# Will this change to a Trainium2 kernel pass its check?

The kernel runs 3 model parts in a row (electra, cnx2, lstm) on the 8 cores of one Trainium2 chip. It is written with Tile and Bass and kept as a source tree under src/, which a build step joins into one file. The check builds it, runs it in the instruction-level simulator with the race detector on, and compares the outputs with a reference. The source before the change passes.

## The change

~~~diff
--- a/src/cnx2/layer.py
+++ b/src/cnx2/layer.py
@@ -16,13 +16,13 @@
         prepare.fold_up(env, s, b)
         if b == 0:
             prepare.diagonals(env, s, 1, 0, 2)
-        load(2, h_mail[1])
-        if b == 0:
+        load(2 if b == 0 else 1, h_mail[1])
+        if b == 1:
             s.need(env.nc.gpsimd, "c_hall1")
             leave.share(env, s)
         ffn.up(env, s, b)
         response.share(env, s, b, z_mail)
-        load(2 if b == 0 else 5, z_mail)
+        load(2 if b == 0 else 6, z_mail)
         if b == 0:
             prepare.diagonals(env, s, 1, 2, 4)
         response.scale(env, s)
--- a/src/electra/rows.py
+++ b/src/electra/rows.py
@@ -7,7 +7,7 @@
 from src.electra.config import D, EPS, HEADS, KEEP
 Act = mybir.ActivationFunctionType
 HALF = D // 2
-def between(env, s, loads):
+def between(env, s):
     nc, a, vec, x1, pool = env.nc, env.arena, env.arena["e_vec"], env.arena["e_x1"], s.pool
     columns.turn(env, s, "e_stage", 16, (0, 1), "col_a")
     edge_masks(env, s)
@@ -15,7 +15,6 @@
     s.note("e_x1", (pool, pool(nc.gpsimd.tensor_tensor(out=x1[:], in0=a["e_res"][:], in1=vec[:, 0, :], op=Op.add))))
     pool(nc.gpsimd.tensor_tensor(out=a["e_bias"][:], in0=vec[:, 2, :], in1=vec[:, 3, :], op=Op.add))
     s.done(pool, pool.n, "e_res", "e_bias")
-    env.stream.issue_pool(s, loads)
     prepare.cols(env, s, 0, (0, 1))
     prepare.diagonals(env, s, 0, 0, 3)
 def normalize(env, s, parts, residual):
--- a/src/schedule.py
+++ b/src/schedule.py
@@ -27,9 +27,10 @@
     issue(s, eloads.residual(env) + thin[0:12])
     qkv.run(env, s)
     attend.run(env, s)
-    rows.between(env, s, lloads.w_back(env, "pool")[12:24])
+    rows.between(env, s)
     issue(s, down[1:] + cloads.weights(env, 0) + thin[24:] + lloads.initial(env), gate=s.board["e_mixR"][0])
     marks = rows.mix_out(env, s)
+    env.stream.issue_pool(s, lloads.w_back(env, "pool")[12:24])
     hid = ffn.up(env, s, marks)
     cprep.cols(env, s, 1, (2, 0))
     prepare.initial(env, s, (2, 1))
~~~

## Review

The diff moves env.stream.issue_pool from src/electra/rows.py to src/schedule.py after rows.mix_out, and alters load counts and the leave.share step in src/cnx2/layer.py. Starting from the schedule hunk: in what order do the stages, loads and queue issues stand around the moved call?

~~~text
$ cat -n src/schedule.py | sed -n '1,70p'
1	from src.cnx2 import layer as cnx2
2	from src.cnx2 import loads as cloads
3	from src.cnx2 import prepare as cprep
4	from src.common import columns, constants, exchange
5	from src.common.lines import section
6	from src.common.map import place
7	from src.electra import attend, ffn, leave, qkv, rows
8	from src.electra import loads as eloads
9	from src.lstm import layer as lstm
10	from src.lstm import loads as lloads
11	from src.lstm import prepare
12	from src.lstm import rows as lrows
13	def electra(env, s):
14	    issue = env.stream.issue
15	    x, small = eloads.first(env)
16	    issue(s, x)
17	    issue(s, small, queue=env.nc.scalar)
18	    constants.build(env, s, 3072)
19	    exchange.hello(env, s)
20	    env.read_core_index("pool")
21	    env.stream.issue_pool(s, eloads.rows(env), columns.loads(env, "e_stage", eloads.vectors(env)), cloads.small(env, 0), cloads.small(env, 1), lloads.state(env))
22	    down = eloads.third(env)
23	    env.stream.hold(env.nc.sync, "e_wv")
24	    issue(s, eloads.second(env) + down[0:1])
25	    env.read_core_index("sp")
26	    wide, thin = lloads.w_in(env), lloads.w_back(env)
27	    issue(s, eloads.residual(env) + thin[0:12])
28	    qkv.run(env, s)
29	    attend.run(env, s)
30	    rows.between(env, s, lloads.w_back(env, "pool")[12:24])
31	    issue(s, down[1:] + cloads.weights(env, 0) + thin[24:] + lloads.initial(env), gate=s.board["e_mixR"][0])
32	    marks = rows.mix_out(env, s)
33	    hid = ffn.up(env, s, marks)
34	    cprep.cols(env, s, 1, (2, 0))
35	    prepare.initial(env, s, (2, 1))
36	    cprep.diagonals(env, s, 0, 3, 7)
37	    leave.turn(env, s, ffn.down(env, s, hid))
38	    return cloads.weights(env, 1) + wide + lloads.mlp_small(env) + lloads.mlp(env)
39	def run(env):
40	    place(env.arena)
41	    constants.identity(env)
42	    with section(env, "main") as s:
43	        left = electra(env, s)
44	        cnx2.run(env, s, left)
45	        posts = lstm.run(env, s, left)
46	        banks = [b[:] for b in env.arena.banks]
47	        for line in (s.pe, s.act, s.dve):
48	            s.done(line, line.n, *banks)
49	    leave.store(env)
50	    lrows.store(env)
51	    for p in posts:
52	        p.store()
~~~

src/schedule.py line 30 passes w_back 12:24 to rows.between, whose issue_pool at rows.py line 18 came before line 31's gated issue and mix_out; the new call follows mix_out. From that call in the diff: where is issue_pool defined and called, with its module's other parts?

~~~text
$ grep -rnE 'issue_pool|def (issue|hold|load|share|need|done|free|place|w_back|mix_out|wait|note|w_in|weights|small)\b|h_mail|z_mail|c_hall' src
src/electra/rows.py:18:    env.stream.issue_pool(s, loads)
src/electra/rows.py:34:def mix_out(env, s):
src/electra/leave.py:30:def share(env, s):
src/cnx2/layer.py:5:    h_mail, y_mail = ([Mail(env, f"c_{n}{h}") for h in range(2)] for n in "hy")
src/cnx2/layer.py:6:    z_mail = Mail(env, "c_z")
src/cnx2/layer.py:7:    def load(n, mail):
src/cnx2/layer.py:12:        conv.share(env, s, h_mail)
src/cnx2/layer.py:19:        load(2, h_mail[1])
src/cnx2/layer.py:21:            s.need(env.nc.gpsimd, "c_hall1")
src/cnx2/layer.py:24:        response.share(env, s, b, z_mail)
src/cnx2/layer.py:25:        load(2 if b == 0 else 5, z_mail)
src/cnx2/layer.py:36:        m = h_mail[h].send(env, env.arena["y1all"][:, h, :, :], env.arena["c_y1"][:, h, :], "repeat", "R p f -> S p R f")
src/cnx2/layer.py:37:        s.note(f"y1all{h}", (h_mail[h].arrived, m))
src/cnx2/layer.py:38:        h_mail[h].close(s, [f"c_hall{h}", "y1all"], [f"c_h{h}", "c_y1"])
src/cnx2/layer.py:40:    z_mail.close(s, ["c_sizes"], ["c_ssq"])
src/cnx2/response.py:7:def share(env, s, b, mail):
src/cnx2/plan.py:16:MAIL = [("c_hall0", (128, 8, HK * OWN), BF16), ("c_hall1", (128, 8, HK * OWN), BF16)]
src/cnx2/conv.py:65:def share(env, s, mails):
src/cnx2/conv.py:68:        m = mails[h].send(env, env.arena[f"c_hall{h}"][:], env.arena[f"c_h{h}"][:], "repeat", "R p f -> S p R f")
src/cnx2/conv.py:69:        s.note(f"c_hall{h}", (mails[h].arrived, m))
src/cnx2/ffn.py:15:    hall = [a[f"c_hall{h}"][:].rearrange("p r (k t) -> p r k t", k=HK) for h in range(2)]
src/cnx2/ffn.py:22:    s.need(nc.tensor, "c_hall0")
src/cnx2/ffn.py:25:    s.need(nc.tensor, "c_hall1")
src/cnx2/ffn.py:37:    s.done(pe, pe.n, "c_hall0", "c_hall1", f"c_wup{b}")
src/cnx2/loads.py:3:def small(env, b):
src/cnx2/loads.py:7:def weights(env, b):
src/schedule.py:21:    env.stream.issue_pool(s, eloads.rows(env), columns.loads(env, "e_stage", eloads.vectors(env)), cloads.small(env, 0), cloads.small(env, 1), lloads.state(env))
src/common/lines.py:9:    def hold(self, engine, mark):
src/common/lines.py:15:    def done(self, line, mark, *names):
src/common/lines.py:22:    def note(self, name, *marks):
src/common/lines.py:24:    def need(self, engine, *names):
src/common/stream.py:10:    def issue(self, s, loads, queue=None, gate=None):
src/common/stream.py:20:    def issue_pool(self, s, *groups):
src/common/stream.py:30:    def hold(self, engine, *names, first=None):
src/common/map.py:6:def place(a):
src/lstm/recur.py:50:    def share(self, i):
src/lstm/post.py:11:    def note(self, key, line, m):
src/lstm/post.py:13:    def need(self, engine, *keys):
src/lstm/loads.py:12:def w_in(env):
src/lstm/loads.py:15:def w_back(env, queue="sp"):
(42 lines in all)
~~~

The grep put issue_pool at src/common/stream.py line 20, beside issue at 10 and hold at 30. From that name: what waits does issue_pool place on gpsimd, how does a load queue's semaphore count, and does hold depend on the order of issue?

~~~text
$ cat -n src/common/stream.py | sed -n '1,60p'
1	RING = 12
2	LOADED = 16
3	class Load:
4	    def __init__(self, name, dst, src):
5	        self.name, self.dst, self.src = name, dst, src
6	class Stream:
7	    def __init__(self, env):
8	        self.env, self.at, self.own, self.here = env, 0, 0, {}
9	        self.ring = [env.tc.alloc_semaphore(f"load{i}") for i in range(RING)]
10	    def issue(self, s, loads, queue=None, gate=None):
11	        eng = queue or self.env.nc.sync
12	        if gate and loads:
13	            gate[0].hold(eng, gate[1])
14	        for load in loads:
15	            slot, turn = self.at % RING, self.at // RING
16	            self.at += 1
17	            if turn:
18	                eng.wait_ge(self.ring[slot], LOADED * turn)
19	            self.start(s, eng, load, self.ring[slot], LOADED * (turn + 1))
20	    def issue_pool(self, s, *groups):
21	        for group in groups:
22	            self.own += 1
23	            sem = self.env.tc.alloc_semaphore(f"pload{self.own}")
24	            for load in group:
25	                self.start(s, self.env.nc.gpsimd, load, sem, LOADED * len(group))
26	    def start(self, s, eng, load, sem, count):
27	        eng.dma_start(out=load.dst, in_=load.src).then_inc(sem, LOADED)
28	        self.here.setdefault(load.name, {})[sem.num] = (sem, count)
29	        s.done_at.setdefault((sem, count), []).append(self.env.arena[load.name][:])
30	    def hold(self, engine, *names, first=None):
31	        for name in names:
32	            for sem, count in [*self.here[name].values()][:first]:
33	                engine.wait_ge(sem, count)
~~~

The grep put load at line 7 of src/cnx2/layer.py, with calls at lines 19 and 25 and the need of c_hall1 at line 21. From the diff's first hunk: what does load take from left, which semaphore gates it, and where does leave.share stand against the mail sends?

~~~text
$ cat -n src/cnx2/layer.py | sed -n '1,50p'
1	from src.cnx2 import conv, ffn, finish, prepare, response
2	from src.common.exchange import Mail
3	from src.electra import leave
4	def run(env, s, loads):
5	    h_mail, y_mail = ([Mail(env, f"c_{n}{h}") for h in range(2)] for n in "hy")
6	    z_mail = Mail(env, "c_z")
7	    def load(n, mail):
8	        env.stream.issue(s, [loads.pop(0) for _ in range(min(n, len(loads)))], gate=(mail.arrived, mail.arrived.n))
9	    s.meet(env.nc.scalar, env.nc.vector)
10	    for b in range(2):
11	        conv.norm(env, s, conv.conv(env, s, b, lambda k: k % 4 if b == 0 else k))
12	        conv.share(env, s, h_mail)
13	        if b == 0:
14	            finish.enter(env, s)
15	        finish.residual(env, s, b)
16	        prepare.fold_up(env, s, b)
17	        if b == 0:
18	            prepare.diagonals(env, s, 1, 0, 2)
19	        load(2, h_mail[1])
20	        if b == 0:
21	            s.need(env.nc.gpsimd, "c_hall1")
22	            leave.share(env, s)
23	        ffn.up(env, s, b)
24	        response.share(env, s, b, z_mail)
25	        load(2 if b == 0 else 5, z_mail)
26	        if b == 0:
27	            prepare.diagonals(env, s, 1, 2, 4)
28	        response.scale(env, s)
29	        ffn.down(env, s, b, y_mail)
30	        if b == 0:
31	            prepare.diagonals(env, s, 1, 4, 7)
32	        finish.add(env, s, b == 1)
33	        load(4 if b == 0 else 0, y_mail[1])
34	    for h in range(2):
35	        s.need(env.nc.gpsimd, f"c_y1{h}")
36	        m = h_mail[h].send(env, env.arena["y1all"][:, h, :, :], env.arena["c_y1"][:, h, :], "repeat", "R p f -> S p R f")
37	        s.note(f"y1all{h}", (h_mail[h].arrived, m))
38	        h_mail[h].close(s, [f"c_hall{h}", "y1all"], [f"c_h{h}", "c_y1"])
39	        y_mail[h].close(s, ["c_recv"], ["c_send"])
40	    z_mail.close(s, ["c_sizes"], ["c_ssq"])
~~~

stream.py lines 20-25 give each pool group one semaphore of its own and no wait of its own; layer.py lines 19-25 show the moved load and leave.share, whose b == 0 use becomes b == 1. From leave.share in the diff: what tile does it send, when must it be done, and what does it read?

~~~text
$ cat -n src/electra/leave.py | sed -n '1,60p'
1	from concourse import mybir
2	from concourse.alu_op_type import AluOpType as Op
3	from src.common.exchange import Mail
4	from src.common.heat import heat, transpose
5	from src.electra.config import A_ROWS, B_ROWS, HALO, KEEP, WIN
6	Act = mybir.ActivationFunctionType
7	def turn(env, s, marks):
8	    nc, a, ident, col, pe, act, dve, xb = env.nc, env.arena, env.arena["ident"], env.arena["col_a"], s.pe, s.act, s.dve, env.arena["c_xb"]
9	    heat(env, s.take((1, 0)), 5)
10	    for k in range(4):
11	        bank = (1 + k // 2, k % 2)
12	        ps = s.take(bank)[:, 0:WIN]
13	        dve.hold(nc.tensor, marks[k])
14	        m = pe(transpose(env, ps, a["e_nx"][0:WIN, 128 * k:128 * k + 128], ident[0:WIN, 0:WIN]))
15	        if k % 2:
16	            pe.hold(nc.scalar, m)
17	            s.give(bank, act, act(nc.scalar.activation(xb[:, k, :], ps, Act.Identity, bias=col[:, 12 + k:13 + k], scale=col[:, 8 + k:9 + k])))
18	        else:
19	            pe.hold(nc.vector, m)
20	            s.give(bank, dve, dve(nc.vector.tensor_scalar(out=xb[:, k, :], in0=ps, scalar1=col[:, 8 + k:9 + k], scalar2=col[:, 12 + k:13 + k], op0=Op.mult, op1=Op.add)))
21	    act.hold(nc.vector, act.n)
22	    dve.hold(nc.vector, dve.n)
23	    s.need(nc.vector, "edge")
24	    for i, edge in enumerate((slice(0, HALO), slice(WIN - HALO, WIN))):
25	        dve(nc.vector.tensor_scalar(out=xb[:, 0:4, edge], in0=xb[:, 0:4, edge], scalar1=a["edge"][:, i:i + 1], scalar2=None, op0=Op.mult))
26	    s.note("c_xb", (dve, dve.n))
27	    s.done(pe, pe.n, "e_nx")
28	    s.done(act, act.n, "col_a")
29	    s.done(dve, dve.n, "col_a")
30	def share(env, s):
31	    a, mail = env.arena, Mail(env, "e_y0")
32	    s.need(env.nc.gpsimd, "e_y0")
33	    mail.send(env, a["e_y0all"][:], a["e_y0"][:], "repeat", "R p f -> S p R f")
34	    mail.close(s, ["e_y0all"], ["e_y0"])
35	def store(env):
36	    nc, a, y = env.nc, env.arena, env.outs[0]
37	    al = a["e_y0all"]
38	    nc.sync.dma_start(out=y[256:640, :].rearrange("(r p) d -> p r d", p=B_ROWS), in_=al[HALO:HALO + B_ROWS, :, :])
39	    nc.sync.dma_start(out=y[0:256, :].rearrange("(r p) d -> p r d", p=A_ROWS), in_=al[WIN:KEEP, :, :])
~~~

The function place of src/common/map.py is called at src/schedule.py line 40 and placed by the first grep at map.py line 6. From that name: at what offsets do the tiles of the w_back destination and of leave.share lie, and which tiles share their bytes?

~~~text
$ cat -n src/common/map.py | sed -n '1,60p'
1	from src.cnx2 import plan as cnx2
2	from src.common import constants
3	from src.common.arena import TOTAL
4	from src.electra import plan as electra
5	from src.lstm import plan as lstm
6	def place(a):
7	    small = a.stack(0, constants.PLAN + cnx2.CONSTS + cnx2.SHARED + lstm.CONSTS)
8	    weights = a.stack(small, electra.WEIGHTS)
9	    assert a.stack(small, lstm.MLP + lstm.POST_ROWS) <= weights
10	    kept = a.stack(weights, electra.KEPT + cnx2.MAIL + cnx2.KEPT)
11	    state = a.stack(kept, lstm.STATE)
12	    bridge = a.stack(state, electra.CONSTS + electra.BRIDGE)
13	    work = max(a.stack(bridge, electra.FRONT), a.stack(bridge, electra.BACK), a.stack(state, cnx2.WORK))
14	    cweights = a.stack(work, cnx2.WEIGHTS)
15	    assert a.stack(work, lstm.POST) <= cweights
16	    end = a.stack(cweights, lstm.RECUR + lstm.STORED)
17	    assert end <= TOTAL
~~~

leave.py lines 30-34 open a new Mail named e_y0 and send e_y0 into e_y0all; map.py lines 10-17 stack regions without tile names. stream.py line 32's [:first] slice makes hold depend on issue order where first is passed. Which holds pass first, and where are e_y0, e_y0all and the w_back tile used?

~~~text
$ grep -rnE 'stream\.hold|first=|e_y0|w_back|w_in|l_wb|l_wi|l_w|class Mail|class Lines|class Section|STATE =|RECUR =|BACK =|WORK =|KEPT =|WEIGHTS =|BRIDGE =|e_res|e_bias' src
src/electra/rows.py:14:    env.stream.hold(nc.gpsimd, "e_res", "e_vec")
src/electra/rows.py:15:    s.note("e_x1", (pool, pool(nc.gpsimd.tensor_tensor(out=x1[:], in0=a["e_res"][:], in1=vec[:, 0, :], op=Op.add))))
src/electra/rows.py:16:    pool(nc.gpsimd.tensor_tensor(out=a["e_bias"][:], in0=vec[:, 2, :], in1=vec[:, 3, :], op=Op.add))
src/electra/rows.py:17:    s.done(pool, pool.n, "e_res", "e_bias")
src/electra/rows.py:38:    env.stream.hold(nc.tensor, "e_wo")
src/electra/rows.py:50:    s.note("e_x1", (pool, pool(nc.gpsimd.tensor_tensor(out=x1[:], in0=x1[:], in1=a["e_bias"][:], op=Op.add))))
src/electra/plan.py:3:WEIGHTS = [
src/electra/plan.py:11:    ("e_res", (KEEP, D), BF16), ("e_stage", (16, 128), BF16), ("col_a", (128, 16), F32),
src/electra/plan.py:13:BRIDGE = [
src/electra/plan.py:14:    ("e_mixT", (64, 648), BF16), ("e_mixR", (64, HEADS, KEEP), BF16), ("e_x1", (KEEP, D), F32), ("e_bias", (KEEP, D), F32), ("e_mv", (KEEP, 8), F32),
src/electra/plan.py:20:BACK = [
src/electra/plan.py:24:KEPT = [("e_y0", (KEEP, D), BF16), ("e_y0all", (KEEP, HEADS, D), BF16)]
src/electra/leave.py:31:    a, mail = env.arena, Mail(env, "e_y0")
src/electra/leave.py:32:    s.need(env.nc.gpsimd, "e_y0")
src/electra/leave.py:33:    mail.send(env, a["e_y0all"][:], a["e_y0"][:], "repeat", "R p f -> S p R f")
src/electra/leave.py:34:    mail.close(s, ["e_y0all"], ["e_y0"])
src/electra/leave.py:37:    al = a["e_y0all"]
src/electra/ffn.py:31:    env.stream.hold(nc.tensor, "e_brow", "e_wup")
src/electra/ffn.py:53:    env.stream.hold(nc.tensor, "e_wdown")
src/electra/ffn.py:64:    m = pool(nc.gpsimd.tensor_tensor(out=a["e_y0"][:], in0=a["e_nx"][:], in1=vec[:, 4, :], op=Op.mult))
src/electra/ffn.py:66:    s.note("e_y0", (pool, pool(nc.gpsimd.tensor_tensor(out=a["e_y0"][:], in0=a["e_y0"][:], in1=vec[:, 5, :], op=Op.add))))
src/electra/ffn.py:70:    s.done(pool, pool.n, "e_vec", "e_bias", "e_x1", "e_nx", "e_y0")
src/electra/loads.py:24:    x, res, pid = env.ins["electra_x"], env.arena["e_res"], env.pid["sp"]
src/electra/loads.py:25:    return [Load("e_res", res[0:WIN - HALO, :], x[bass.ds(pid * B_ROWS + 253, WIN - HALO), :]),
src/electra/loads.py:26:            Load("e_res", res[WIN - HALO:WIN, :], x[bass.ds((pid * B_ROWS + 304) % 640, HALO), :]),
src/electra/loads.py:27:            Load("e_res", res[WIN:KEEP, :], x[bass.ds(pid * A_ROWS, A_ROWS), :])]
src/electra/qkv.py:8:    pe, act, dve, hold = s.pe, s.act, s.dve, env.stream.hold
src/electra/qkv.py:11:        hold(nc.tensor, "e_x", first=1 if t < 2 else None)
src/cnx2/plan.py:3:WEIGHTS = [(f"c_{n}{b}", s, BF16) for b in range(2) for n, s in (
src/cnx2/plan.py:8:WORK = [
src/cnx2/plan.py:17:KEPT = [("c_y1", (128, 2, HK * OWN), BF16), ("y1all", (128, 2, 8, HK * OWN), BF16), ("y1t", (128, KT, POS), BF16)]
src/cnx2/ffn.py:44:    env.stream.hold(nc.tensor, f"c_wdown{b}")
src/cnx2/prepare.py:20:    env.stream.hold(nc.tensor, f"c_wup{b}")
src/schedule.py:23:    env.stream.hold(env.nc.sync, "e_wv")
src/schedule.py:26:    wide, thin = lloads.w_in(env), lloads.w_back(env)
src/schedule.py:30:    rows.between(env, s, lloads.w_back(env, "pool")[12:24])
src/common/lines.py:11:class Section:
src/common/stream.py:30:    def hold(self, engine, *names, first=None):
src/common/columns.py:13:    env.stream.hold(nc.tensor, stage)
src/common/exchange.py:3:class Mail:
(74 lines in all)
~~~

From w_back and w_in, which the first grep put at lines 12-15 of src/lstm/loads.py: which arena tiles and slices do these loads write, which queue does the "pool" argument select, and what do loads at positions 9 and later in left contain?

~~~text
$ cat -n src/lstm/loads.py | sed -n '1,50p'
1	from concourse import bass
2	from src.common import columns
3	from src.common.stream import Load
4	from src.lstm.config import BATCH, CT, SLOTS, UNITS, V
5	def state(env):
6	    a, ins, u0 = env.arena, env.ins, env.pid["pool"] * UNITS
7	    return [Load("l_h0", a["l_h0"][:], ins["lstm_h0"]),
8	            *[Load("l_c0", a["l_c0"][BATCH * j:BATCH * j + BATCH, :], ins["lstm_c0"][:, bass.ds(u0 + V * j, V)]) for j in range(CT)]]
9	def initial(env):
10	    a, b_in = env.arena, env.ins["lstm_b_in"].rearrange("(g u) -> g u", g=4)[:, bass.ds(env.pid["sp"] * UNITS, UNITS)]
11	    return [Load("l_bin", a["l_bin"][:], b_in.partition_broadcast(128))]
12	def w_in(env):
13	    src = env.ins["lstm_w_in"].rearrange("(k p) (g u) -> p k g u", p=128, g=4)[:, :, :, bass.ds(env.pid["sp"] * UNITS, UNITS)]
14	    return [Load("l_win", env.arena["l_win"][:, 6 * h:6 * h + 6, g, :], src[:, 6 * h:6 * h + 6, g, :]) for g in range(4) for h in range(2)]
15	def w_back(env, queue="sp"):
16	    src = env.ins["lstm_w_back"].rearrange("(r s q) (g u) -> s g r q u", r=8, s=SLOTS, q=16, g=4)[:, :, :, :, bass.ds(env.pid[queue] * UNITS, UNITS)]
17	    return [Load("l_wback", env.arena["l_wback"][:, s, g, :], src[s, g]) for s in range(SLOTS) for g in range(4)]
18	def mlp_small(env):
19	    a, ins = env.arena, env.ins
20	    out = columns.loads(env, "l_stage", [ins[f"lstm_{n}"] for n in ("g_m", "b_m", "b_mup")])
21	    out += [Load("l_bo", a["l_bo"][:], ins["lstm_b_o"].partition_broadcast(128)), Load("l_bmd", a["l_bmd"][:], ins["lstm_b_mdown"].partition_broadcast(128))]
22	    return out
23	def mlp(env):
24	    a, ins = env.arena, env.ins
25	    wo = ins["lstm_w_o"].rearrange("(r s q) c -> s r q c", r=8, s=SLOTS, q=16)
26	    out = [Load("l_wo", a["l_wo"][:, s, :], wo[s]) for s in range(SLOTS)]
27	    up = ins["lstm_w_mup"].rearrange("(k p) c -> p k c", p=128)
28	    out += [Load("l_wmup", a["l_wmup"][:, 3 * h:3 * h + 3, :], up[:, 3 * h:3 * h + 3, :]) for h in range(4)]
29	    down = ins["lstm_w_mdown"].rearrange("(m p) c -> p m c", p=128)
30	    return out + [Load("l_wmdown", a["l_wmdown"][:, m, :], down[:, m, :]) for m in range(3)]
~~~

src/lstm/loads.py lines 15-17 show w_back writes l_wback in slot-and-gate pieces; plan.py line 24 keeps e_y0 and e_y0all in electra.KEPT, and the printed lines show a call passing first only at qkv.py line 11; that output was cut. From lstm.run(env, s, left) at schedule.py line 45: when are the rest of left issued, gated and held?

~~~text
$ cat -n src/lstm/layer.py | sed -n '1,60p'
1	from concourse import mybir
2	from src.common import tables
3	from src.common.exchange import Mail
4	from src.common.heat import heat
5	from src.lstm import prepare, rows
6	from src.lstm.config import GROUP, SLOTS, STEPS
7	from src.lstm.post import Post
8	from src.lstm.recur import Recurrence
9	Act = mybir.ActivationFunctionType
10	PLAN = {
11	    4: ["0.project"], 5: ["0.share_x", "0.stats"], 6: ["0.turn"], 7: ["0.up01"], 8: ["0.up2", "1.project"], 9: ["1.share_x", "0.down", "1.stats"],
12	    10: ["0.share_parts", "1.turn", "0.total"], 11: ["0.share_out", "1.up0"],
13	}
14	HEATS = (4, 4, 4, 4, 3, 4, 3, 2, 2, 2, 3)
15	TAIL = ["2.project", "2.share_x", "1.up12", "1.down", "heat 4", "2.stats", "x 1.share_parts", "2.turn", "2.up", "2.down",
16	        "2.share_parts", "1.total", "1.share_out", "heat 5", "2.total", "2.share_out"]
17	SENDS = ("share_x", "share_parts", "share_out")
18	LOADS = (4, 3, 2, 2, 1, 1, 1)
19	def run(env, s, loads):
20	    mails = {n: Mail(env, f"l_{n}") for n in ("x", "p0", "p1", "o0", "o1", "o2")}
21	    posts, rec = [Post(env, s, g, mails["x"], mails[f"p{g % 2}"], mails[f"o{g}"]) for g in range(3)], Recurrence(env, s)
22	    env.stream.issue(s, [loads.pop(0) for _ in range(5)], gate=s.board["y1all1"][0])
23	    tables.warm(env, s, Act.Sigmoid)
24	    rows.gather(env, s)
25	    for i in range(STEPS):
26	        step(env, s, rec, posts, i)
27	        if i < len(LOADS):
28	            env.stream.issue(s, [loads.pop(0) for _ in range(min(LOADS[i], len(loads)))], gate=(rec.mails[i % 2].arrived, rec.arrived[i + 1]))
29	        if i == 8:
30	            rec.mails[0].arrived.hold(env.nc.sync, rec.arrived[9])
31	    assert not loads
32	    rec.close()
33	    rec.mails[(STEPS - 1) % 2].arrived.hold(env.nc.vector, rec.arrived[STEPS])
34	    posts[2].keep(STEPS - 1)
35	    tables.warm(env, s, Act.Sqrt)
36	    for name in TAIL:
37	        if name.startswith("heat"):
38	            heat(env, s.take((3, 1)), int(name[5:]))
39	        elif name.startswith("x "):
40	            s.need(env.nc.gpsimd, "xall2")
41	            stage(posts, name[2:])
42	        else:
43	            stage(posts, name)
44	    return posts
45	def stage(posts, name):
46	    g, what = name.split(".")
47	    getattr(posts[int(g)], what)()
48	def step(env, s, rec, posts, i):
49	    nc, names = env.nc, PLAN.get(i, [])
50	    if i == 0:
51	        env.stream.hold(nc.tensor, "l_bin", "l_win", "l_wback")
52	        s.need(nc.tensor, "part", "l_start")
53	        rec.bias(0)
54	        rec.gates_h(0, stop=False)
55	        s.need(nc.tensor, "y1t_first0")
56	        rec.gates_x(0, (0, 1, 2, 6, 7, 8))
57	        s.need(nc.tensor, "y1t_first1")
58	        rec.ready = s.pe(rec.gates_x(0, (3, 4, 5, 9, 10, 11), stop=True))
59	        s.need(nc.tensor, "y1t")
60	    else:
~~~

lstm/layer.py line 51 holds l_wback and l_win without first, after all fifteen loads of cnx2 (2+2+4+2+5 before, 2+2+4+1+6 now) and the five of line 22. From Mail in leave.py line 31 and exchange.py line 3: what does send wait on, which engine issues it, and do Mails share semaphores or queue state that order leave.share's send?

~~~text
$ cat -n src/common/exchange.py | sed -n '1,60p'
1	from src.common.lines import Line
2	ARRIVED = 16
3	class Mail:
4	    def __init__(self, env, name):
5	        self.arrived = Line(env.tc, f"{name}_in", ARRIVED, fresh=True)
6	        self.sent = Line(env.tc, f"{name}_out", env.nc.gpsimd.remote_dma_broadcast_local_sem_inc)
7	        env.transfers += [self.arrived, self.sent]
8	    def send(self, env, dst, src, kind, pattern, **sizes):
9	        env.nc.gpsimd.remote_dma_broadcast_einops(dst, src, self.arrived.sem, self.sent.sem, sizes=sizes or None, **{kind: pattern})
10	        self.arrived.n += ARRIVED
11	        self.sent.n += self.sent.step
12	        return self.arrived.n
13	    def close(self, s, dst, src):
14	        s.done(self.arrived, self.arrived.n, *dst)
15	        s.done(self.sent, self.sent.n, *src)
16	def hello(env, s):
17	    a, mail = env.arena, Mail(env, "hello")
18	    s.need(env.nc.gpsimd, "half")
19	    mail.send(env, a["hello"][:].rearrange("p (r f) -> p r f", f=1), a["half"][0:1, 0:1], "repeat", "R p f -> S p R f")
20	    mail.close(s, ["hello"], ["half"])
~~~

exchange.py lines 4-15 show a new pair of Lines per Mail and sends on gpsimd with no wait of their own, so the kernel's explicit waits before a send stand in the calling code. From s.need at layer.py line 21, placed by grep in src/common/lines.py: how do Line, hold, note, need and done treat marks, and does need outlive a later note of the same name?

~~~text
$ cat -n src/common/lines.py | sed -n '1,70p'
1	from contextlib import contextmanager
2	class Line:
3	    def __init__(self, tc, name, step=1, fresh=False):
4	        self.sem, self.step, self.n, self.name = tc.alloc_semaphore(name, fresh=fresh), step, 0, name
5	    def __call__(self, inst):
6	        inst.then_inc(self.sem, self.step)
7	        self.n += self.step
8	        return self.n
9	    def hold(self, engine, mark):
10	        engine.wait_ge(self.sem, mark)
11	class Section:
12	    def __init__(self, env, done):
13	        self.env, self.done_at, self.board, self.credit = env, done, {}, {}
14	        self.pe, self.act, self.dve, self.pool = env.lines
15	    def done(self, line, mark, *names):
16	        whole = [self.env.arena[n][:] if isinstance(n, str) else self.env.arena.pair_of(n) for n in names]
17	        self.done_at.setdefault((line.sem, mark), []).extend(whole)
18	    def close_lines(self):
19	        for line in (*self.env.lines, *self.env.transfers):
20	            if line.n:
21	                self.done_at.setdefault((line.sem, line.n), [])
22	    def note(self, name, *marks):
23	        self.board[name] = marks
24	    def need(self, engine, *names):
25	        for name in names:
26	            for line, mark in self.board[name]:
27	                line.hold(engine, mark)
28	    def meet(self, *engines):
29	        for engine in engines:
30	            for line in self.env.lines:
31	                line.hold(engine, line.n)
32	    def give(self, bank, line, mark):
33	        self.credit[bank] = (line, mark)
34	    def take(self, bank):
35	        if bank in self.credit:
36	            line, mark = self.credit.pop(bank)
37	            line.hold(self.env.nc.tensor, mark)
38	        return self.env.arena.banks[bank[0]][:, bank[1], :]
39	@contextmanager
40	def section(env, name):
41	    done = {}
42	    with env.tc.tile_critical(name=name, done=done):
43	        sec = Section(env, done)
44	        yield sec
45	        sec.close_lines()
~~~

ffn.py lines 22 and 25 put needs of c_hall0 and c_hall1 on the tensor engine; at b == 0 gpsimd loses its own wait on c_hall1 before the z_mail send of response.share. From that call, grep-listed at response.py line 7: what does the send wait on, and which marks connect it to ffn.up's tensor work?

~~~text
$ cat -n src/cnx2/response.py | sed -n '1,50p'
1	from concourse import mybir
2	from concourse.alu_op_type import AluOpType as Op
3	from src.cnx2.config import COL, GRN_EPS, MT
4	from src.common import tables
5	from src.common.heat import heat
6	Act = mybir.ActivationFunctionType
7	def share(env, s, b, mail):
8	    nc, a = env.nc, env.arena
9	    s.need(nc.gpsimd, "c_ssq")
10	    s.note("c_sizes", (mail.arrived, mail.send(env, a["c_sizes"][:], a["c_ssq"][:, 0:MT], "repeat", "R p f -> S p R f")))
11	    tables.warm(env, s, Act.Sqrt)
12	    s.need(nc.scalar, "c_ssq", "tiny")
13	    m = s.act(nc.scalar.activation(a["c_size"][:], a["c_ssq"][:, 0:MT], Act.Sqrt, bias=a["tiny"][:]))
14	    s.act.hold(nc.gpsimd, m)
15	    gs = s.pool(nc.gpsimd.tensor_tensor(out=a["c_gs"][:, 0:MT], in0=a["c_size"][:], in1=a[f"c_col{b}"][:, COL["grn"]:COL["grn"] + MT], op=Op.mult))
16	    s.note("c_gs", (s.pool, gs))
17	    s.done(s.act, m, "c_size", "c_ssq", "tiny")
18	    s.done(s.pool, gs, "c_gs", "c_size", f"c_col{b}")
19	def scale(env, s):
20	    nc, a, pe, act, dve = env.nc, env.arena, s.pe, s.act, s.dve
21	    bank, den, sc, hid = s.take((3, 1)), a["c_den"], a["c_scale"], a["c_hid"]
22	    dve.hold(nc.tensor, dve.n)
23	    heat(env, bank, 6)
24	    s.need(nc.scalar, "c_sizes")
25	    m = act(nc.scalar.activation(a["c_sizes"][:], a["c_sizes"][:], Act.Sqrt, bias=a["tiny"][:]))
26	    act.hold(nc.tensor, m)
27	    m = pe(nc.tensor.matmul(bank[:, 0:24], lhsT=a["mean32"][:], rhs=a["c_sizes"][:].rearrange("p r m -> p (r m)"), start=True, stop=True))
28	    heat(env, s.take((0, 0)), 3)
29	    pe.hold(nc.vector, m)
30	    m = dve(nc.vector.tensor_scalar(out=a["c_junk2"][:], in0=bank[:, 0:24], scalar1=1.0, scalar2=GRN_EPS, op0=Op.mult, op1=Op.add, accum_out=den[:, 0:1]))
31	    s.give((3, 1), dve, m)
32	    dve.hold(nc.vector, m)
33	    m = dve(nc.vector.reciprocal(den[:, 1:2], den[:, 0:1]))
34	    dve.hold(nc.vector, m)
35	    s.need(nc.vector, "c_gs", "c_hid")
36	    m = dve(nc.vector.tensor_scalar(out=sc[:, 0:MT], in0=a["c_gs"][:, 0:MT], scalar1=den[:, 1:2], scalar2=1.0, op0=Op.mult, op1=Op.add))
37	    dve.hold(nc.vector, m)
38	    dve.hold(nc.scalar, m)
39	    s.note("c_hid_0", (dve, dve(nc.vector.tensor_scalar_mul(hid[:, 0, :], hid[:, 0, :], sc[:, 0:1]))))
40	    s.note("c_hid_1", (act, act(nc.scalar.activation(hid[:, 1, :], hid[:, 1, :], Act.Copy, scale=sc[:, 1:2]))))
41	    s.note("c_hid_2", (dve, dve(nc.vector.tensor_scalar_mul(hid[:, 2, :], hid[:, 2, :], sc[:, 2:3]))))
42	    s.done(pe, pe.n, "c_sizes", "mean32")
43	    s.done(act, act.n, "c_hid", "c_scale", "c_sizes")
44	    s.done(dve, dve.n, "c_hid", "c_junk2", "c_den", "c_gs", "c_scale")
~~~

response.py lines 9-10 hold gpsimd for c_ssq before the z send, and lines.py lines 22-27 make need take the latest note; the tensor chain from c_hall1 to c_ssq was not printed. The question left is whether the changed kernel passes.

## Verdict

1. The change issues l_wback pieces 12:24 after mix_out, moves leave.share to b == 1, and gates one load by z_mail instead of h_mail[1].
2. l_wback: stream.py 20-25 gives the group its own semaphore and one total. The slice in line 32 matters only with first, seen at qkv.py 11. lstm/layer.py 51 holds l_wback later, without first. Its placement was not read, so sharing of its bytes stays open; a later write on gpsimd likely adds none.
3. Load counts: 2+2+4+2+5 was 15; 2+2+4+1+6 is 15. lstm/layer.py 22 and 28 therefore pop the same remainder. Between layer.py 19 and 25 stand ffn.up and response.share; c_wdown is held at ffn.py 44, after up's done at 37, so likely in down.
4. e_y0: plan.py 24 and map.py 10 put e_y0 and e_y0all in the kept stack, below cnx2.WORK of line 13. leave.py 31-34 uses a fresh Mail and needs e_y0; store follows the section.
5. c_hall1: at b == 1 gpsimd waits for mark 32 (two sends of 16, exchange.py 10) after its own sends at layer.py 12, so no cycle is seen. The third send follows at layer.py 36.
6. The heaviest risk is the z send at b == 0 without gpsimd's own c_hall1 wait. response.py 9 needs c_ssq, and ffn.py 22-25 holds the tensor engine for both halves. The link to c_ssq was not read, so it is open but likely. The outcome is a pass.

Forecast: passes.

## The check

~~~text
tile_stack_electra_cnx2_lstm.py: 40 modules, 1556 lines
Relative error of output 0 in the simulator: 4.167e-03
Relative error of output 1 in the simulator: 5.171e-03
Relative error of output 2 in the simulator: 6.085e-03
1 passed
~~~

## What the pass rests on

The run passed, which leaves open how the moved l_wback group, pieces 12 to 23 on a semaphore of its own, is kept ahead of its readers. From l_wback in lstm/loads.py line 17 and the hold at lstm/layer.py line 51: which lines place, read or wait for l_wback, and which lines mention pload?

~~~text
$ grep -rnE 'l_wback|pload' src
src/common/stream.py:23:            sem = self.env.tc.alloc_semaphore(f"pload{self.own}")
src/lstm/recur.py:32:        mm = self.gates(i, lambda c: a["l_hT"][:, i, BATCH * c:BATCH * c + BATCH], lambda c: a["l_wback"][:, weight_slot(c), :, :], range(SLOTS), stop=stop)
src/lstm/recur.py:64:        s.done(s.pe, s.pe.n, "l_hT", "l_wback", "l_win", "y1t", "l_bin", "part", "l_h")
src/lstm/layer.py:51:        env.stream.hold(nc.tensor, "l_bin", "l_win", "l_wback")
src/lstm/plan.py:3:RECUR = [("l_win", (128, SLOTS, 4, UNITS), BF16), ("l_wback", (128, SLOTS, 4, UNITS), BF16)]
src/lstm/loads.py:17:    return [Load("l_wback", env.arena["l_wback"][:, s, g, :], src[s, g]) for s in range(SLOTS) for g in range(4)]
~~~

layer.py line 51 is likely where the tensor engine waits for the moved group. From SLOTS in lstm/loads.py line 17, which sets how many pieces w_back yields, and rec.gates_h at lstm/layer.py line 54: what is SLOTS, and where is gates_h defined and called?

~~~text
$ grep -rnE 'SLOTS|gates_h' src/lstm
src/lstm/recur.py:5:from src.lstm.config import BATCH, CT, SLOTS, V, weight_slot
src/lstm/recur.py:19:                                               rhs=w(c)[:, :, V * j:V * j + V], start=start and c == 0, stop=stop and c == SLOTS - 1)
src/lstm/recur.py:25:    def gates_x(self, i, slots=range(SLOTS), stop=False):
src/lstm/recur.py:28:    def gates_h(self, i, stop=True):
src/lstm/recur.py:32:        mm = self.gates(i, lambda c: a["l_hT"][:, i, BATCH * c:BATCH * c + BATCH], lambda c: a["l_wback"][:, weight_slot(c), :, :], range(SLOTS), stop=stop)
src/lstm/config.py:3:SLOTS = 12
src/lstm/layer.py:6:from src.lstm.config import GROUP, SLOTS, STEPS
src/lstm/layer.py:54:        rec.gates_h(0, stop=False)
src/lstm/layer.py:61:        rec.gates_h(i)
src/lstm/layer.py:74:        rec.gates_x(i + 1, range(8, SLOTS))
src/lstm/plan.py:2:from src.lstm.config import BATCH, CT, H, MID, ROWS, SLOTS, STEPS, UNITS, V
src/lstm/plan.py:3:RECUR = [("l_win", (128, SLOTS, 4, UNITS), BF16), ("l_wback", (128, SLOTS, 4, UNITS), BF16)]
src/lstm/plan.py:4:MLP = [("l_wmup", (128, SLOTS, MID), BF16), ("l_wmdown", (128, 3, H), BF16), ("l_wo", (128, SLOTS, UNITS), BF16)]
src/lstm/plan.py:10:    ("l_h0", (BATCH, H), BF16), ("l_h0p", (BATCH, H), BF16), ("l_c0", (128, V), BF16), ("l_hT", (128, STEPS + 1, SLOTS * BATCH), BF16),
src/lstm/plan.py:15:    ("l_y1r", (128, 3, 768), BF16), ("l_tr", (128, SLOTS, ROWS), BF16), ("l_xall", (128, 2, 8, UNITS), BF16), ("l_nT", (128, 2, SLOTS, ROWS), BF16),
src/lstm/prepare.py:3:from src.lstm.config import BATCH, SLOTS, V, weight_slot
src/lstm/prepare.py:7:    h0 = a["l_h0p"][:].rearrange("b (s c) -> b s c", s=SLOTS)
src/lstm/prepare.py:12:    for c in range(SLOTS):
src/lstm/prepare.py:16:    m2 = s.dve(nc.vector.tensor_copy(out=a["l_hT"][:, 0, :], in_=ps[:, 0:SLOTS * BATCH]))
src/lstm/prepare.py:28:    m = fold.bias(env, s, a["l_wmup"], SLOTS, 3, a["l_colb"][:, 12:24], col[:, 24:27], a["l_bmup"][:], (3, 1))
src/lstm/post.py:5:from src.lstm.config import BATCH, EPS, H, ROWS, SLOTS, UNITS, weight_slot
src/lstm/post.py:39:        for c in range(SLOTS):
src/lstm/post.py:40:            mm = nc.tensor.matmul(ps, lhsT=a["l_tr"][:, c, :], rhs=a["l_wo"][:, weight_slot(c), :], start=c == 0, stop=c == SLOTS - 1)
src/lstm/post.py:119:            for k in range(SLOTS):
src/lstm/post.py:122:                mm = nc.tensor.matmul(ps, lhsT=a["l_wmup"][:, k, 128 * m:128 * m + 128], rhs=a["l_nT"][:, self.g % 2, k, :], start=k == 0, stop=k == SLOTS - 1)
src/lstm/loads.py:4:from src.lstm.config import BATCH, CT, SLOTS, UNITS, V
src/lstm/loads.py:16:    src = env.ins["lstm_w_back"].rearrange("(r s q) (g u) -> s g r q u", r=8, s=SLOTS, q=16, g=4)[:, :, :, :, bass.ds(env.pid[queue] * UNITS, UNITS)]
src/lstm/loads.py:17:    return [Load("l_wback", env.arena["l_wback"][:, s, g, :], src[s, g]) for s in range(SLOTS) for g in range(4)]
src/lstm/loads.py:25:    wo = ins["lstm_w_o"].rearrange("(r s q) c -> s r q c", r=8, s=SLOTS, q=16)
src/lstm/loads.py:26:    out = [Load("l_wo", a["l_wo"][:, s, :], wo[s]) for s in range(SLOTS)]
~~~

recur.py line 32 reads l_wback by weight_slot, plan.py line 3 places it in RECUR, and layer.py line 51 is the one hold naming it; pload appears at stream.py line 23 alone. SLOTS is 12, and with four gates g to a slot in lstm/loads.py line 17, pieces 12 to 23 are slots 3 to 5. Does the kernel fail when that hold skips the pool group's semaphore?

The hold at src/lstm/layer.py line 51 makes the tensor engine wait for every semaphore of l_wback before gates_h reads it. The first twelve pieces at src/schedule.py line 27 take all twelve ring slots, so the thirteenth entry is the pool group's semaphore. With first=12 for l_wback that wait alone disappears. Nothing else printed waits for it, so the writes of slots 3 to 5, issued on gpsimd after mix_out, stand unordered against the matmuls of recur.py line 32, and the race detector should report a data race.

~~~diff
--- a/src/lstm/layer.py
+++ b/src/lstm/layer.py
@@ -48,7 +48,8 @@
 def step(env, s, rec, posts, i):
     nc, names = env.nc, PLAN.get(i, [])
     if i == 0:
-        env.stream.hold(nc.tensor, "l_bin", "l_win", "l_wback")
+        env.stream.hold(nc.tensor, "l_bin", "l_win")
+        env.stream.hold(nc.tensor, "l_wback", first=12)
         s.need(nc.tensor, "part", "l_start")
         rec.bias(0)
         rec.gates_h(0, stop=False)
~~~

The check fails with a data race (RaceCondition) on l_wback, between a gpsimd DMA write of slots 3 to 5 and a tensor matmul of gates_h at step 0.

~~~text
tile_stack_electra_cnx2_lstm.py: 40 modules, 1557 lines
E   concourse.bass_interp.WorkerRaceCondition: Worker process crashed during simulation: 1 (exit code 1), 2 (exit code 1), 3 (exit code 1), 4 (exit code 1), 5 (exit code 1), 6 (exit code 1), 8 (exit code 1)
E   Worker 1 raised bass_rust.RaceCondition: Single-core race (core 0)
E   READ(timed_kernel/l_wback_224) without proper synchronization with prior op WRITE(timed_kernel/l_wback_224) that updates pload6 to 16, but this READ only waited on pload6 >= 0. The prior op is SDMA packets on SWDGE queue 0 (qPoolDynamic) engines 0,1,2,3,4,5,6,7 (#30 on engine 0).
E   Prior Instruction I-745 :  PL DMACopy out=[dt.bfloat16@timed_kernel/l_wback_224_set+2304:[[9216, 128], [1, 1], [1, 192]], R64[Pool_bcreg0_lo:Pool_bcreg0_hi]] in=[dt.bfloat16@lstm_w_back_set:R[Pool_tmp_4605][[1179648, 8], [6144, 16], [1, 192]], R64[Pool_bcreg0_lo:Pool_bcreg0_hi]] queue=qPoolDynamic mode=Copy oob_is_err=True cce_op=AluOpType.bypass single_packet=False ant_dge_precooked=False  update:S[pload6]+=16 layer=timed_kernel
E   Current Instruction I-1711 :  PE Matmult out=[dt.float32@pair0_set:[[1024, 32], [1, 192]]] in=[dt.bfloat16@timed_kernel/l_wback_224_set+2304:[[9216, 128], [192, 4], [1, 48]], dt.bfloat16@timed_kernel/l_hT_150_set+32:[[4992, 128], [1, 32]]] start_tensor_calc=False stop_tensor_calc=False tile_size=(128, 32) tile_position=(0, 0)  layer=timed_kernel
E   Prior WRITE AP: PhysicalAccessPattern(ap=[[9216, 128], [1, 1], [1, 192]], offset=2304, dtype=dt.bfloat16, dynamic_ap_info=None, memref='timed_kernel/l_wback_224', memsetref='timed_kernel/l_wback_224_set', shape_register=None, bass_ap=None)
E   Current READ AP: PhysicalAccessPattern(ap=[[9216, 128], [192, 4], [1, 48]], offset=2304, dtype=dt.bfloat16, dynamic_ap_info=None, memref='timed_kernel/l_wback_224', memsetref='timed_kernel/l_wback_224_set', shape_register=None, bass_ap=None)
E   Shadow view of prior WRITE:395
E   Shadow view of current READ:1117
E   Prior Instruction Traceback:
E     File "test_sim_stack_electra_cnx2_lstm.py", line 1161, in test_tile_stack_electra_cnx2_lstm
E       _rtest()
E     File "test_sim_stack_electra_cnx2_lstm.py", line 867, in test_tile_stack_electra_cnx2_lstm
E       _ret = tile_stack_electra_cnx2_lstm_kernel(tc, ins, outs)
E     File "src/main.py:13, in tile_stack_electra_cnx2_lstm_kernel
E       schedule__run(common_env__Env(tc, ins, outs))
E     File "src/schedule.py:44, in schedule__run
E       left = schedule__electra(env, s)
E     File "src/schedule.py:33, in schedule__electra
E       env.stream.issue_pool(s, lstm_loads__w_back(env, "pool")[12:24])
E     File "src/common/stream.py:25, in issue_pool
E       self.start(s, self.env.nc.gpsimd, load, sem, common_stream__LOADED * len(group))
E     File "src/common/stream.py:27, in start
E       eng.dma_start(out=load.dst, in_=load.src).then_inc(sem, common_stream__LOADED)
E   Current Instruction Traceback:
E     File "test_sim_stack_electra_cnx2_lstm.py", line 1161, in test_tile_stack_electra_cnx2_lstm
E       _rtest()
E     File "test_sim_stack_electra_cnx2_lstm.py", line 867, in test_tile_stack_electra_cnx2_lstm
E       _ret = tile_stack_electra_cnx2_lstm_kernel(tc, ins, outs)
E     File "src/main.py:13, in tile_stack_electra_cnx2_lstm_kernel
E       schedule__run(common_env__Env(tc, ins, outs))
E     File "src/schedule.py:46, in schedule__run
E       posts = lstm_layer__run(env, s, left)
E     File "src/lstm/layer.py:26, in lstm_layer__run
E       lstm_layer__step(env, s, rec, posts, i)
E     File "src/lstm/layer.py:55, in lstm_layer__step
E       rec.gates_h(0, stop=False)
E     File "src/lstm/recur.py:32, in gates_h
E       mm = self.gates(i, lambda c: a["l_hT"][:, i, lstm_config__BATCH * c:lstm_config__BATCH * c + lstm_config__BATCH], lambda c: a["l_wback"][:, lstm_config__weight_slot(c), :, :], range(lstm_config__SLOTS), stop=stop)
E     File "src/lstm/recur.py:18, in gates
E       mm = self.env.nc.tensor.matmul(ps[lstm_config__BATCH * j:lstm_config__BATCH * j + lstm_config__BATCH, :].rearrange("p (g v) -> p g v", g=4), lhsT=lhs(c),
E   caused by RuntimeError: in instruction I-1711: OpDebugInfo(OpDebugInfoData { op_name: None, tensorizer_id: None, filename: Some("tile_stack_electra_cnx2_lstm.py"), lineno: Some(1248), bass_funcname: Some("lstm_recur__Recurrence.gates"), kernel_name: Some("test_tile_stack_electra_cnx2_lstm:timed_kernel"), 
E   (The other workers' errors are in this exception's `raised`, and on stderr.)
1 failed
~~~

## Why

In the changed kernel, src/schedule.py issues pieces 12 to 23 of l_wback on gpsimd after rows.mix_out, and stream.py counts them on a semaphore of their own, pload6 in the failing run. The hold at src/lstm/layer.py line 51 makes the tensor engine wait for that group's full count before gates_h reads l_wback. With first=12 for l_wback, worker 1 raised RaceCondition: a matmul from recur.py line 32 had waited only for pload6 >= 0. That run isolates this wait; the moved leave.share and the changed load counts in src/cnx2/layer.py are borne out only by the pass as a whole. In these runs l_wback passed with the pool group issued before or after mix_out under the full hold, and raced when the group came after mix_out and the hold left its semaphore out.

Read before the verdict: src/schedule.py:1-70, src/common/stream.py:1-60, src/cnx2/layer.py:1-50, src/electra/leave.py:1-60, src/common/map.py:1-60, src/lstm/loads.py:1-50, src/lstm/layer.py:1-60, src/common/exchange.py:1-60, src/common/lines.py:1-70, src/cnx2/response.py:1-50.
